# Will this change to a Trainium2 kernel pass its check?

The kernel runs 3 model parts in a row (sdxl, openelm, qwen317) on the 8 cores of one Trainium2 chip. It is written with Tile and Bass and kept as a source tree under src/, which a build step joins into one file. The check builds it, runs it in the instruction-level simulator with the race detector on, and compares the outputs with a reference. The source before the change passes.

## The change

~~~diff
--- a/src/openelm/hand_over.py
+++ b/src/openelm/hand_over.py
@@ -1,4 +1,3 @@
-from src.common.kernel import Act
 from src.common.order import section
 from src.common.outputs import to_rank_zero
 from src.openelm import qkv
--- a/src/qwen317/ffn.py
+++ b/src/qwen317/ffn.py
@@ -1,7 +1,7 @@
 from src.common.arena import BF16
 from src.common.banks import Banks
 from src.common.consts import vec
-from src.common.exchange import ALL, all_gather, send
+from src.common.exchange import all_gather, send
 from src.common.kernel import Act, Alu
 from src.common.matmul import accumulate, gated
 from src.common.order import section
--- a/src/sdxl/ln1.py
+++ b/src/sdxl/ln1.py
@@ -3,24 +3,17 @@
 from src.common.kernel import Act, Alu
 from src.common.warm import warm
 from src.sdxl.config import EPS
-def stats_dve(s, x, st, bn):
+def stats(s, x, st, bn):
     dve = s.dve
     for i in range(4):
         n = dve.did(dve.eng.bn_stats(out=bn[:, i, :], in_=x[:, 320 * i:320 * i + 320]))
     dve.wait(dve, n)
     return dve.did(dve.eng.bn_aggr(out=st[:, 0:2], in_=bn))
-def stats_act(s, x, st, junk):
-    act = s.act
-    act.wait(act, act.did(act.eng.activation(junk[:, :], x[:, :], Act.Copy, accum_out=st[:, 2:3])))
-    act.wait(act, act.did(act.eng.activation(st[:, 0:1], st[:, 2:3], Act.Copy, scale=-1.0 / 1280)))
-    return act.did(act.eng.activation(junk[:, :], x[:, :], Act.Square, bias=st[:, 0:1], accum_out=st[:, 1:2]))
-def normalize(s, x, xn, st, by_act, n):
-    act, dve = s.act, s.dve
-    r = st[:, 3:4]
-    act.wait(act if by_act else dve, n)
-    act.wait(act, act.did(act.eng.activation(r, st[:, 1:2], Act.Ln, scale=1.0 / 1280 if by_act else 1.0, bias=s.k.eps[EPS])))
-    dve.wait(act, act.did(act.eng.activation(r, r, Act.Exp, scale=-0.5)))
-    return dve.did(dve.eng.tensor_scalar(out=xn[:, :], in0=x[:, :], scalar1=st[:, 0:1], scalar2=r, op0=Alu.add if by_act else Alu.subtract, op1=Alu.mult))
+def rstd(s, st, n):
+    act, r = s.act, st[:, 2:3]
+    act.wait(s.dve, n)
+    act.wait(act, act.did(act.eng.activation(r, st[:, 1:2], Act.Ln, bias=s.k.eps[EPS])))
+    return act.did(act.eng.activation(r, r, Act.Exp, scale=-0.5))
 def turn(s, normed):
     k, t, pe, act, dve = s.k, s.k.t, s.pe, s.act, s.dve
     banks = t.banks("ln1", "turned")
@@ -43,14 +36,19 @@
             ready[kk] = dve, dve.did(dve.eng.tensor_scalar(out=out, in0=src, scalar1=g, scalar2=b, op0=Alu.mult, op1=Alu.add))
     return {kk: ready[kk] for kk in (4, 0, 5, 6, 1, 7, 2, 8, 3, 9)}
 def run(s):
-    t, st = s.k.t, s.k.t["st1"]
+    t, st, dve = s.k.t, s.k.t["st1"], s.dve
     s.act.eng.preload_act_table_set("natural_log_exp_and_others")
     copy = turn_vectors(s, 0, t.bank("ln1", "vectors"))
     warm(s, 10, "ln1")
-    a = stats_dve(s, t["x0"], st[:, 0:4], st[:, 16:40].rearrange("p (a b) -> p a b", b=6))
-    b = stats_act(s, t["x1"], st[:, 4:8], t["junk"])
-    normed = [normalize(s, t["x0"], t["xn0"], st[:, 0:4], False, a)]
-    s.dve.wait(s.dve, copy())
-    normed.append(normalize(s, t["x1"], t["xn1"], st[:, 4:8], True, b))
+    found = [rstd(s, st[:, 4 * j:4 * j + 4], stats(s, t[f"x{j}"], st[:, 4 * j:4 * j + 4], st[:, 8 + 24 * j:32 + 24 * j].rearrange("p (a b) -> p a b", b=6)))
+             for j in range(2)]
+    normed = []
+    for j in range(2):
+        dve.wait(s.act, found[j])
+        normed.append(dve.did(dve.eng.tensor_scalar(out=t[f"xn{j}"][:, :], in0=t[f"x{j}"][:, :], scalar1=st[:, 4 * j:4 * j + 1],
+                                                    scalar2=st[:, 4 * j + 2:4 * j + 3], op0=Alu.subtract, op1=Alu.mult)))
+    copied = copy()
+    dve.wait(dve, copied)
+    s.act.wait(dve, copied)
     return turn(s, normed)
 
--- a/src/sdxl/plan.py
+++ b/src/sdxl/plan.py
@@ -38,7 +38,6 @@
     ("y0R", 166912, [128, 8, 640], BF16, "s_ffn", "e_ffn"),
     *((f"x{j}", 156672 + 2560 * j, [128, 1280], BF16, "setup", "s_self") for j in range(2)),
     *((f"xn{j}", 161792 + 2560 * j, [128, 1280], BF16, "s_self", "s_self") for j in range(2)),
-    ("junk", 146432, [128, 1280], BF16, "s_self", "s_self"),
     ("st1", 132608, [128, 64], F32, "s_self", "s_self"),
     ("st2", 132864, [128, 30], F32, "s_self", "s_self"),
     ("hT", 177152, [128, 10, 256], BF16, "s_self", "s_self"),
--- a/src/sdxl/qkv.py
+++ b/src/sdxl/qkv.py
@@ -30,7 +30,7 @@
             cols = slice(128 * i, 128 * i + m)
             project("q", i, m, HALF, lambda kk: t["s_wq"][:, kk, cols], hT, (dve, act)[i % 2], t["qT"][0:m, i, :], SCALE)
         s.finished(s.pe, "s_wq", "s_wk", "s_wv", "hT", "xn0", "xn1", "ident", "vstage0")
-        s.finished(act, "qT", "hT", "junk", "st1", "vecs0", "epsc", "x1", *k.pair)
+        s.finished(act, "qT", "hT", "st1", "vecs0", "epsc", *k.pair)
         s.finished(dve, "qT", "hT", "st1", "vecs0", "x0", "x1", "xn0", "xn1", *k.pair)
 def exchange(k):
     t = k.t
~~~

## Review

The change moves the statistics of x1 from the scalar engine to the vector engine in src/sdxl/ln1.py and drops the tile junk. What does the present ln1.py order, including turn?

~~~text
$ cat -n src/sdxl/ln1.py | sed -n '1,60p'
1	from src.common.arena import BF16
2	from src.common.consts import turn_vectors, vec
3	from src.common.kernel import Act, Alu
4	from src.common.warm import warm
5	from src.sdxl.config import EPS
6	def stats_dve(s, x, st, bn):
7	    dve = s.dve
8	    for i in range(4):
9	        n = dve.did(dve.eng.bn_stats(out=bn[:, i, :], in_=x[:, 320 * i:320 * i + 320]))
10	    dve.wait(dve, n)
11	    return dve.did(dve.eng.bn_aggr(out=st[:, 0:2], in_=bn))
12	def stats_act(s, x, st, junk):
13	    act = s.act
14	    act.wait(act, act.did(act.eng.activation(junk[:, :], x[:, :], Act.Copy, accum_out=st[:, 2:3])))
15	    act.wait(act, act.did(act.eng.activation(st[:, 0:1], st[:, 2:3], Act.Copy, scale=-1.0 / 1280)))
16	    return act.did(act.eng.activation(junk[:, :], x[:, :], Act.Square, bias=st[:, 0:1], accum_out=st[:, 1:2]))
17	def normalize(s, x, xn, st, by_act, n):
18	    act, dve = s.act, s.dve
19	    r = st[:, 3:4]
20	    act.wait(act if by_act else dve, n)
21	    act.wait(act, act.did(act.eng.activation(r, st[:, 1:2], Act.Ln, scale=1.0 / 1280 if by_act else 1.0, bias=s.k.eps[EPS])))
22	    dve.wait(act, act.did(act.eng.activation(r, r, Act.Exp, scale=-0.5)))
23	    return dve.did(dve.eng.tensor_scalar(out=xn[:, :], in0=x[:, :], scalar1=st[:, 0:1], scalar2=r, op0=Alu.add if by_act else Alu.subtract, op1=Alu.mult))
24	def turn(s, normed):
25	    k, t, pe, act, dve = s.k, s.k.t, s.pe, s.act, s.dve
26	    banks = t.banks("ln1", "turned")
27	    views = [b.bitcast(BF16).rearrange("p (k n) -> p k n", k=4) for b in banks]
28	    turned, ready = {}, {}
29	    for j in range(2):
30	        pe.wait(dve, normed[j])
31	        for kk in range(10):
32	            inst = pe.eng.transpose(views[kk // 4][:, kk % 4, 128 * j:128 * j + 128], t[f"xn{j}"][:, 256 * (kk // 2) + kk % 2:256 * (kk // 2) + 256:2], t["ident"][:, :])
33	            if kk % 4 == 3 or kk == 9:
34	                turned[kk // 4] = pe.did(inst)
35	    for kk in range(10):
36	        out, src = t["hT"][:, kk, :], views[kk // 4][:, kk % 4, :]
37	        g, b = (vec(k, name, 5 * (kk % 2) + kk // 2) for name in ("sdxl_g_a", "sdxl_b_a"))
38	        if kk < 4:
39	            act.wait(pe, turned[kk // 4])
40	            ready[kk] = act, act.did(act.eng.activation(out, src, Act.Identity, bias=b, scale=g))
41	        else:
42	            dve.wait(pe, turned[kk // 4])
43	            ready[kk] = dve, dve.did(dve.eng.tensor_scalar(out=out, in0=src, scalar1=g, scalar2=b, op0=Alu.mult, op1=Alu.add))
44	    return {kk: ready[kk] for kk in (4, 0, 5, 6, 1, 7, 2, 8, 3, 9)}
45	def run(s):
46	    t, st = s.k.t, s.k.t["st1"]
47	    s.act.eng.preload_act_table_set("natural_log_exp_and_others")
48	    copy = turn_vectors(s, 0, t.bank("ln1", "vectors"))
49	    warm(s, 10, "ln1")
50	    a = stats_dve(s, t["x0"], st[:, 0:4], st[:, 16:40].rearrange("p (a b) -> p a b", b=6))
51	    b = stats_act(s, t["x1"], st[:, 4:8], t["junk"])
52	    normed = [normalize(s, t["x0"], t["xn0"], st[:, 0:4], False, a)]
53	    s.dve.wait(s.dve, copy())
54	    normed.append(normalize(s, t["x1"], t["xn1"], st[:, 4:8], True, b))
55	    return turn(s, normed)
~~~

The diff also removes junk from src/sdxl/plan.py and from the finished list in qkv.py. Which tiles does plan.py place near bytes 132608, 146432 and 156672, and between which names such as setup and s_self do they live?

~~~text
$ cat -n src/sdxl/plan.py | sed -n '1,75p'
1	from src.common.arena import F32, BF16
2	BANKS = {
3	    "ln1": [("turned", (0, 1, 2), ()), ("vectors", (7,), ()), ("spare", (6,), ())],
4	    "qkv": [("spare", (6,), ()), ("k", (4, 5, 6), ("spare",)), ("v", (7, 0), ()), ("q", (1, 2, 3), ())],
5	    "attn": [("scores", (0, 1), ()), ("turned", (2, 3), ()), ("mixed", (4, 5, 6), ()), ("spare", (7,), ())],
6	    "cross_kv": [("rows", (0, 1, 2, 3), ()), ("mem", (6, 7), ()), ("rows2", (4, 5, 6, 7), ("mem",)), ("product", (4,), ("rows2",))],
7	    "rows": [("sums", (0, 1), ()), ("small", (2,), ()), ("turned", (3,), ()), ("vectors", (7,), ()), ("spare", (6,), ())],
8	    "cross": [("queries", (4, 5), ()), ("keys_turned", (7, 6), ()), ("queries_turned", (6,), ("keys_turned",)), ("scores", (0, 1, 2), ()),
9	              ("turned", (4, 5, 3), ("queries",)), ("spare", (7,), ("keys_turned",)),
10	              ("mixed", (6, 7), ("keys_turned", "queries_turned", "spare")), ("next", (0, 1), ("scores",))],
11	    "ffn": [("spare", (7,), ()), ("ring", tuple(range(8)), ("spare",))],
12	    "sum": [("sums", (6, 7), ()), ("spare", (4,), ())],
13	}
14	REGIONS = [
15	    ("s_wq", 0, [128, 10, 320], BF16, "setup", "s_self"),
16	    ("s_wk", 6400, [128, 10, 320], BF16, "setup", "s_self"),
17	    ("s_wv", 12800, [128, 10, 320], BF16, "setup", "s_self"),
18	    ("s_wckv", 19200, [128, 2, 16, 160], BF16, "setup", "s_ckv"),
19	    ("s_wo", 29440, [128, 12, 1280], BF16, "setup", "s_oproj"),
20	    ("s_wcq", 60160, [128, 10, 1280], BF16, "setup", "s_cq"),
21	    ("s_wco", 85760, [128, 10, 1280], BF16, "setup", "s_rows"),
22	    ("s_wg", 0, [128, 10, 640], BF16, "s_mix", "s_ffn"),
23	    ("s_wu", 12800, [128, 10, 640], BF16, "s_mix", "s_ffn"),
24	    ("s_wdn", 111360, [128, 5, 1280], BF16, "s_mix", "s_ffn"),
25	    ("permS", 130304, [128, 128], BF16, "setup", "e_in"),
26	    ("stl", 132352, [128, 20], F32, "s_rows", "s_rows"),
27	    ("resid", 133376, [128, 640], F32, "s_oproj", "end"),
28	    ("rows6", 166912, [2, 6, 640], BF16, "setup", "s_rows"),
29	    ("row_down", 135936, [2, 640], BF16, "setup", "e_in"),
30	    ("norm4", 161792, [128, 4, 640], BF16, "s_ckv", "s_rows"),
31	    ("xg", 199680, [128, 640], F32, "s_rows", "s_rows"),
32	    ("mixR", 139776, [128, 3, 256], BF16, "s_ckv", "s_rows"),
33	    ("ckR", 141312, [128, 8, 160], BF16, "s_ckv", "s_rows"),
34	    ("cvR", 143872, [128, 8, 160], BF16, "s_ckv", "s_rows"),
35	    ("h3Ra", 146432, [128, 8, 320], BF16, "s_ag", "s_ffn"),
36	    ("h3Rb", 151552, [128, 8, 320], BF16, "s_ag", "s_ffn"),
37	    ("rsR", 156672, [128, 8, 640], BF16, "s_rs", "e_in"),
38	    ("y0R", 166912, [128, 8, 640], BF16, "s_ffn", "e_ffn"),
39	    *((f"x{j}", 156672 + 2560 * j, [128, 1280], BF16, "setup", "s_self") for j in range(2)),
40	    *((f"xn{j}", 161792 + 2560 * j, [128, 1280], BF16, "s_self", "s_self") for j in range(2)),
41	    ("junk", 146432, [128, 1280], BF16, "s_self", "s_self"),
42	    ("st1", 132608, [128, 64], F32, "s_self", "s_self"),
43	    ("st2", 132864, [128, 30], F32, "s_self", "s_self"),
44	    ("hT", 177152, [128, 10, 256], BF16, "s_self", "s_self"),
45	    ("qT", 187392, [128, 3, 256], BF16, "s_self", "s_self"),
46	    ("kTo", 188928, [128, 3, 256], BF16, "s_self", "s_self"),
47	    ("kTr", 190464, [128, 3, 256], BF16, "s_self", "s_self"),
48	    ("vo", 192000, [128, 2, 320], BF16, "s_self", "s_self"),
49	    ("vr", 193280, [128, 2, 320], BF16, "s_self", "s_self"),
50	    ("P", 194560, [128, 4, 512], BF16, "s_self", "s_self"),
51	    ("PT", 198656, [128, 2, 4, 256], BF16, "s_self", "s_self"),
52	    ("mixS", 202752, [128, 8, 3, 32], BF16, "setup", "s_ckv"),
53	    ("xr", 204800, [128, 640], BF16, "setup", "s_oproj"),
54	    ("mem", 111360, [128, 2048], BF16, "setup", "s_ckv"),
55	    ("memT", 115456, [128, 16, 128], BF16, "s_ckv", "s_ckv"),
56	    ("ckvS", 146432, [128, 320], BF16, "s_ckv", "s_ckv"),
57	    ("ckT", 179712, [128, 10, 128], BF16, "s_rows", "s_rows"),
58	    ("c_xn", 182272, [128, 640], BF16, "s_rows", "s_rows"),
59	    ("h2T", 183552, [128, 10, 64], BF16, "s_rows", "s_rows"),
60	    ("cq", 184832, [128, 640], BF16, "s_rows", "s_rows"),
61	    ("cqT", 186112, [128, 10, 64], BF16, "s_rows", "s_rows"),
62	    ("cmT", 187392, [128, 10, 64], BF16, "s_rows", "s_rows"),
63	    ("cP", 194560, [128, 10, 128], BF16, "s_rows", "s_rows"),
64	    ("cPT", 197120, [128, 10, 128], BF16, "s_rows", "s_rows"),
65	    ("stc", 132864, [128, 32], F32, "s_rows", "s_rows"),
66	    ("f_xn", 177152, [128, 640], BF16, "s_rows", "s_rows"),
67	    ("h3S", 178432, [128, 10, 64], BF16, "s_rows", "s_ag"),
68	    ("hid", 187392, [128, 5, 512], BF16, "s_ffn", "s_ffn"),
69	    ("gel", 192512, [128, 2, 512], BF16, "s_ffn", "s_ffn"),
70	    *((f"rsS{m}", 194560 + 2560 * m, [128, 1280], BF16, "s_ffn", "s_rs") for m in range(4)),
71	    ("y0", 204800, [128, 640], BF16, "e_in", "e_ffn"),
72	]
~~~

The diff takes junk and x1 out of the act list of finished in src/sdxl/qkv.py. What surrounds that list, and what does the section use and wait for?

~~~text
$ cat -n src/sdxl/qkv.py | sed -n '1,60p'
1	from src.common.exchange import to_sibling
2	from src.common.matmul import accumulate
3	from src.common.order import section
4	from src.common.warm import warm
5	from src.sdxl import ln1
6	from src.sdxl.config import HALF, HEADS, SCALE, SLOTS
7	def run(k):
8	    t = k.t
9	    with section(k, "qkv") as s:
10	        act, dve, pool = s.act, s.dve, s.pool
11	        s.finished(pool, "kTo")
12	        pool.did(pool.eng.memset(t["kTo"][64:128, 2, :], 0.0))
13	        ready = ln1.run(s)
14	        warm(s, 2, "qkv")
15	        hT = lambda kk: t["hT"][:, kk, :]
16	        def project(what, i, m, n, lhs, rhs, lane, out, scale=None):
17	            ps = t.bank("qkv", what, i)[0:m, 0:n]
18	            lane.take(s.pe, accumulate(s, ps, lhs, rhs, ready, ready=ready), out, ps, scale)
19	        for i, m in enumerate(SLOTS):
20	            cols = slice(128 * i, 128 * i + m)
21	            project("k", i, m, HALF, lambda kk: t["s_wk"][:, kk, cols], hT, (act, dve)[i % 2], t["kTo"][0:m, i, :])
22	        s.ready(act, act.n, t["kTo"])
23	        s.ready(dve, dve.n, t["kTo"])
24	        for j in range(2):
25	            project("v", j, 128, 64 * HEADS, lambda kk: t["hT"][:, kk, 128 * j:128 * j + 128], lambda kk: t["s_wv"][:, kk, :],
26	                    (dve, act)[j], t["vo"][:, j, :])
27	        s.ready(act, act.n, t["vo"])
28	        s.ready(dve, dve.n, t["vo"])
29	        for i, m in enumerate(SLOTS):
30	            cols = slice(128 * i, 128 * i + m)
31	            project("q", i, m, HALF, lambda kk: t["s_wq"][:, kk, cols], hT, (dve, act)[i % 2], t["qT"][0:m, i, :], SCALE)
32	        s.finished(s.pe, "s_wq", "s_wk", "s_wv", "hT", "xn0", "xn1", "ident", "vstage0")
33	        s.finished(act, "qT", "hT", "junk", "st1", "vecs0", "epsc", "x1", *k.pair)
34	        s.finished(dve, "qT", "hT", "st1", "vecs0", "x0", "x1", "xn0", "xn1", *k.pair)
35	def exchange(k):
36	    t = k.t
37	    to_sibling(k, "siblings", [(t["kTr"], t["kTo"]), (t["vr"], t["vo"])])
~~~

The diff removes the import of Act from openelm/hand_over.py and ALL from qwen317/ffn.py. Where in src/ do the names junk and ALL and the imports of Act appear?

~~~text
$ grep -rnE '\bjunk\b|\bALL\b|hand_over|import.*Act|def finished|"x1"|xn1' src
src/main.py:5:from src.openelm import attn as e_attn, ffn as e_ffn, hand_over, loads as e_loads, plan as e_plan, qkv as e_qkv, tables
src/main.py:47:        hand_over.finish(k)
src/main.py:50:            hand_over.run(k)
src/main.py:54:        hand_over.send_out(k)
src/main.py:63:        hand_over.store_out(k)
src/sdxl/cross.py:3:from src.common.kernel import Act, Alu, AX
src/sdxl/plan.py:41:    ("junk", 146432, [128, 1280], BF16, "s_self", "s_self"),
src/sdxl/ffn.py:5:from src.common.kernel import Act
src/sdxl/qkv.py:32:        s.finished(s.pe, "s_wq", "s_wk", "s_wv", "hT", "xn0", "xn1", "ident", "vstage0")
src/sdxl/qkv.py:33:        s.finished(act, "qT", "hT", "junk", "st1", "vecs0", "epsc", "x1", *k.pair)
src/sdxl/qkv.py:34:        s.finished(dve, "qT", "hT", "st1", "vecs0", "x0", "x1", "xn0", "xn1", *k.pair)
src/sdxl/ln1.py:3:from src.common.kernel import Act, Alu
src/sdxl/ln1.py:12:def stats_act(s, x, st, junk):
src/sdxl/ln1.py:14:    act.wait(act, act.did(act.eng.activation(junk[:, :], x[:, :], Act.Copy, accum_out=st[:, 2:3])))
src/sdxl/ln1.py:16:    return act.did(act.eng.activation(junk[:, :], x[:, :], Act.Square, bias=st[:, 0:1], accum_out=st[:, 1:2]))
src/sdxl/ln1.py:51:    b = stats_act(s, t["x1"], st[:, 4:8], t["junk"])
src/sdxl/ln1.py:54:    normed.append(normalize(s, t["x1"], t["xn1"], st[:, 4:8], True, b))
src/qwen317/ffn.py:4:from src.common.exchange import ALL, all_gather, send
src/qwen317/ffn.py:5:from src.common.kernel import Act, Alu
src/common/quarter.py:2:from src.common.kernel import Act, Alu
src/common/outputs.py:1:from src.common.exchange import ALL
src/common/outputs.py:12:    with k.tc.collective(replica_groups=ALL, shared_outs=[dst[:]], sems=1, stream=name) as cc:
src/common/order.py:35:    def finished(self, lane, *tensors):
src/common/fold.py:2:from src.common.kernel import Act, Alu
src/common/exchange.py:4:ALL = [list(range(8))]
src/common/exchange.py:10:    with k.tc.collective(replica_groups=ALL, shared_outs=acquire, sems=1) as cc:
src/common/exchange.py:18:    with k.tc.collective(replica_groups=ALL, shared_outs=acquire, sems=1) as cc:
src/common/exchange.py:27:        with k.tc.collective(replica_groups=ALL, shared_outs=[dst for dst, _ in pairs], sems=len(pairs)) as cc:
src/common/exchange.py:39:    with k.tc.collective(replica_groups=ALL, shared_outs=[dst[:] for dst, _ in pairs], sems=len(pairs), stream=name) as cc:
src/common/softmax.py:1:from src.common.kernel import Act, Alu, AX
src/openelm/hand_over.py:1:from src.common.kernel import Act
src/openelm/ffn.py:3:from src.common.kernel import Act
src/openelm/qkv.py:3:from src.common.kernel import Act, Alu, AX
~~~

The statistics scratch of the new code spans floats 8 to 56 of 64 in st1, and normed now precedes copy on the vector engine. How do section, finished, ready and the lanes create waits and counts in src/common/order.py?

~~~text
$ cat -n src/common/order.py | sed -n '1,80p'
1	from contextlib import contextmanager
2	from concourse import mybir
3	class Lane:
4	    def __init__(self, name, eng, sem):
5	        self.name, self.eng, self.sem = name, eng, sem
6	        self.start()
7	    def start(self):
8	        self.n, self.seen = 0, {}
9	    def did(self, inst):
10	        inst.then_inc(self.sem, 1)
11	        self.n += 1
12	        return self.n
13	    def wait(self, lane, n=None):
14	        n = lane.n if n is None else n
15	        if self.seen.get(lane.name, 0) < n:
16	            self.eng.wait_ge(lane.sem, n)
17	            self.seen[lane.name] = n
18	    def copy(self, out, src, scale=None):
19	        if self.name == "act":
20	            return self.did(self.eng.copy(out, src) if scale is None else self.eng.activation(out, src, mybir.ActivationFunctionType.Copy, scale=scale))
21	        if scale is None:
22	            return self.did(self.eng.tensor_copy(out, src))
23	        return self.did(self.eng.tensor_scalar(out=out, in0=src, scalar1=scale, scalar2=None, op0=mybir.AluOpType.mult))
24	    def take(self, pe, n, out, src, scale=None):
25	        self.wait(pe, n)
26	        return self.copy(out, src, scale)
27	class Section:
28	    def __init__(self, k, done):
29	        self.k, self.done, self.last = k, done, []
30	        self.pe, self.act, self.dve, self.pool = (k.lanes[n] for n in ("pe", "act", "dve", "pool"))
31	        for lane in k.lanes.values():
32	            lane.start()
33	    def ready(self, lane, n, *tensors):
34	        self.done.setdefault((lane.sem, n), []).extend(t[:] for t in tensors)
35	    def finished(self, lane, *tensors):
36	        self.last.append((lane, [self.k.t[t] if isinstance(t, str) else t for t in tensors]))
37	    def close(self):
38	        for lane, tensors in self.last:
39	            self.ready(lane, lane.n, *tensors)
40	@contextmanager
41	def section(k, name):
42	    done = {}
43	    with k.tc.tile_critical(name=name, done=done):
44	        s = Section(k, done)
45	        yield s
46	        s.close()
~~~

The imports show vec and turn_vectors in src/common/consts.py. What does that file hold ahead of the copy?

~~~text
$ cat -n src/common/consts.py | sed -n '1,70p'
1	from src.common.arena import F32, BF16
2	from src.common.kernel import Alu
3	VECTORS = {"sdxl_g_a": (0, 5, 256, 2), "sdxl_b_a": (0, 5, 256, 2), "sdxl_b_gate": (1, 5, 128, 1), "sdxl_b_up": (1, 5, 128, 1),
4	           "openelm_g_a": (1, 4, 384, 3), "openelm_g_m": (1, 4, 384, 3), "qwen317_g_m": (1, 4, 512, 4)}
5	def places(group):
6	    out, a, b = {}, 0, 0
7	    for name, (g, rows, width, tiles) in VECTORS.items():
8	        if g == group:
9	            out[name] = (a, b)
10	            a, b = a + width, b + rows * tiles
11	    return out
12	REGIONS = [
13	    ("ident", 130048, [128, 128], BF16, "setup", "end"),
14	    ("pair2", 130560, [128, 128], F32, "setup", "end"),
15	    ("pair4", 131072, [128, 128], F32, "setup", "end"),
16	    ("vecs0", 131584, [128, 20], F32, "s_self", "s_self"),
17	    ("vecs1", 131680, [128, 50], F32, "s_rows", "end"),
18	    ("vstage0", 209152, [5, 512], BF16, "setup", "s_self"),
19	    ("vstage1", 206080, [5, 1536], BF16, "setup", "s_rows"),
20	    ("epsc", 211904, [128, 2], F32, "setup", "end"),
21	    ("lanes2", 132096, [2, 128], BF16, "setup", "e_in"),
22	    ("identf", 211968, [128, 128], F32, "setup", "end"),
23	]
24	def make(s):
25	    t, pool = s.k.t, s.pool
26	    identf = t["identf"]
27	    s.k.eps = {}
28	    n = pool.did(pool.eng.memset(identf[:, :], 1.0))
29	    for i, e in enumerate((1e-5, 1e-6)):
30	        s.k.eps[e] = t["epsc"][:, i:i + 1]
31	        pool.did(pool.eng.memset(s.k.eps[e], e))
32	    pool.wait(pool, n)
33	    pool.wait(pool, pool.did(pool.eng.affine_select(out=identf[:, :], in_=identf[:, :], pattern=[[-1, 128]], compare_op=Alu.is_equal, fill=0.0,
34	                                                    base=0, channel_multiplier=1)))
35	    pool.did(pool.eng.tensor_copy(t["ident"][:, :], identf[:, :]))
36	    pool.did(pool.eng.memset(t["mixS"][:], 0.0))
37	    lanes = t["lanes2"]
38	    n = pool.did(pool.eng.memset(lanes[:], 1.0))
39	    for sign, base in ((1, 0), (-1, 63)):
40	        pool.wait(pool, n)
41	        n = pool.did(pool.eng.affine_select(out=lanes[:], in_=lanes[:], pattern=[[sign, 128]], compare_op=Alu.is_ge, fill=0.0, base=base, channel_multiplier=-64 * sign))
42	    s.finished(pool, identf, t["ident"], t["epsc"], t["mixS"], lanes)
43	def make_pairs(s):
44	    t, pool = s.k.t, s.pool
45	    identf, pair2, pair4 = t["identf"], t["pair2"], t["pair4"]
46	    do = lambda inst: pool.wait(pool, pool.did(inst))
47	    do(pool.eng.tensor_tensor(out=pair2[:, 0:64], in0=identf[:, 0:64], in1=identf[:, 64:128], op=Alu.add))
48	    do(pool.eng.tensor_tensor(out=pair4[:, 0:32], in0=pair2[:, 0:32], in1=pair2[:, 32:64], op=Alu.add))
49	    do(pool.eng.tensor_scalar(out=pair2[:, 0:64], in0=pair2[:, 0:64], scalar1=0.5, scalar2=None, op0=Alu.mult))
50	    pool.did(pool.eng.tensor_copy(pair2[:, 64:128], pair2[:, 0:64]))
51	    for q in range(1, 4):
52	        pool.did(pool.eng.tensor_copy(pair4[:, 32 * q:32 * q + 32], pair4[:, 0:32]))
53	    s.finished(pool, identf, pair2, pair4)
54	def make_orders(s):
55	    t, pool = s.k.t, s.pool
56	    identf = t["identf"]
57	    pool.did(pool.eng.tensor_copy(t["permS"][:, :].rearrange("p (c m t) -> p c m t", c=2, m=4), identf[:, :].rearrange("p (m c t) -> p c m t", m=4, c=2)))
58	    pool.did(pool.eng.tensor_copy(t["permE"][:, :].rearrange("p (q m t) -> p q m t", q=4, m=2), identf[:, :].rearrange("p (m q t) -> p q m t", m=2, q=4)))
59	    pool.did(pool.eng.tensor_copy(t["pickQ"][:, :].rearrange("p (q t) -> p q t", q=4), identf[:, :].rearrange("p (q e) -> p q e", q=4)[:, :, 0:16]))
60	    s.finished(pool, identf, t["permS"], t["permE"], t["pickQ"])
61	def small_loads(k, group):
62	    out, stage = [], k.t[f"vstage{group}"]
63	    for name, (a, _) in places(group).items():
64	        _, rows, width, _ = VECTORS[name]
65	        out.append((stage, stage[0:rows, a:a + width], k.ins[name].rearrange("(r n) -> r n", r=rows)))
66	    return out
67	def turn_vectors(s, group, bank):
68	    t, ps, last = s.k.t, bank.bitcast(BF16), 0
69	    for name, (a, b) in places(group).items():
70	        _, rows, width, tiles = VECTORS[name]
~~~

The plan gives offsets with two further names, such as setup and s_self. How does the placement in src/common/arena.py treat them?

~~~text
$ cat -n src/common/arena.py | sed -n '1,80p'
1	from concourse import mybir
2	F32, BF16 = mybir.dt.float32, mybir.dt.bfloat16
3	SLAB = 212480
4	SIZE = {F32: 4, BF16: 2}
5	class Arena:
6	    def __init__(self, nc, steps):
7	        self.nc, self.steps, self.regions, self.at, self.uses = nc, steps, [], {}, {}
8	        slab = nc.alloc_sbuf_tensor("arena", [128, SLAB // 4], F32)
9	        self.base = nc.lookup_mloc(slab).addr
10	        self.pair = [nc.alloc_psum_tensor(f"pair{i}", [128, 2, 512], F32) for i in range(4)]
11	    def plan_banks(self, table):
12	        for stage, uses in table.items():
13	            taken = {}
14	            for use, banks, leaving in uses:
15	                for other, theirs in taken.items():
16	                    assert other in leaving or not set(banks) & set(theirs), f"{stage}: {use} takes banks of {other}"
17	                taken[use] = banks
18	            self.uses[stage] = taken
19	    def banks(self, stage, use):
20	        return [self.pair[q // 2][:, q % 2, :] for q in self.uses[stage][use]]
21	    def bank(self, stage, use, i=0):
22	        return self.banks(stage, use)[i]
23	    def pair_of(self, stage, use, i=0):
24	        a, b = self.uses[stage][use][2 * i:2 * i + 2]
25	        assert a % 2 == 0 and b == a + 1
26	        return self.pair[a // 2]
27	    def place(self, name, offset, shape, dtype, first, last):
28	        size = SIZE[dtype]
29	        for n in shape[1:]:
30	            size *= n
31	        a, b = self.steps.index(first), self.steps.index(last)
32	        assert a <= b and name not in self.at, f"{name}: {first} comes after {last}, or a name used twice"
33	        assert offset % 32 == 0 and offset + size <= SLAB, f"{name}: [{offset}, {offset + size}) does not fit"
34	        for other, lo, hi, c, d in self.regions:
35	            clash = offset < hi and lo < offset + size and a <= d and c <= b
36	            assert not clash, f"{name} and {other} share bytes while both are live"
37	        self.regions.append((name, offset, offset + size, a, b))
38	        self.at[name] = self.nc.alloc_sbuf_tensor_at(name, list(shape), dtype, offset=self.base + offset)
39	    def place_all(self, table):
40	        for row in table:
41	            self.place(*row)
42	    def __getitem__(self, name):
43	        return self.at[name]
~~~

The grep showed calls of hand_over in src/main.py. In what order do the steps s_self, s_ckv and the ones before them come?

~~~text
$ cat -n src/main.py | sed -n '1,80p'
1	from src.common import consts, setup
2	from src.common.kernel import Kernel
3	from src.common.order import section
4	from src.common.stream import Stream
5	from src.openelm import attn as e_attn, ffn as e_ffn, hand_over, loads as e_loads, plan as e_plan, qkv as e_qkv, tables
6	from src.qwen317 import ffn as q_ffn, intake as q_intake, loads as q_loads, plan as q_plan
7	from src.sdxl import attn, cross_kv, ffn, loads as s_loads, plan as s_plan, qkv, rows
8	STEPS = ["setup", "s_self", "s_ckv", "s_mix", "s_oproj", "s_cq", "s_rows", "s_ag", "s_ffn", "s_rs", "e_in", "e_kv", "e_attn", "e_ag", "e_ffn", "e_rs",
9	         "q_in", "q_ag", "q_ffn", "q_rs", "q_sum", "end"]
10	ALL8, FOUR = ("core_a", "core_b", "hbm"), ("core_a", "core_b")
11	def input_shard_spec():
12	    spec = {n: (None, FOUR) for n in ("sdxl_w_q", "sdxl_w_k", "sdxl_w_v")}
13	    for n in ("sdxl_w_ck", "sdxl_w_cv", "sdxl_w_gate", "sdxl_w_up", "openelm_w_gate", "openelm_w_up", "qwen317_w_gate", "qwen317_w_up"):
14	        spec[n] = (None, ALL8)
15	    for n in ("sdxl_w_down", "openelm_w_down", "qwen317_w_down"):
16	        spec[n] = (ALL8, None)
17	    return spec | {"sdxl_b_gate": (ALL8,), "sdxl_b_up": (ALL8,)}
18	def tile_stack_sdxl_openelm_qwen317_kernel(tc, ins, outs):
19	    k = Kernel(tc, ins, outs, STEPS)
20	    t = k.t
21	    for table in (consts.REGIONS, s_plan.REGIONS, e_plan.REGIONS, q_plan.REGIONS):
22	        t.place_all(table)
23	    for table in (s_plan.BANKS, e_plan.BANKS, q_plan.BANKS):
24	        t.plan_banks(table)
25	    stream = Stream(k, s_loads.loads(k) | e_loads.loads(k) | q_loads.loads(k))
26	    with tc.manual_schedule():
27	        stream.go("x", "qkv")
28	        stream.go("mem", "wo", "wcq0")
29	        setup.load_first(k)
30	        with section(k, "constants") as s:
31	            consts.make(s)
32	        qkv.run(k)
33	        qkv.exchange(k)
34	        setup.load(k)
35	        attn.run(k)
36	        attn.exchange(k)
37	        stream.go("wcq1", hold=["mixR"])
38	        cross_kv.run(k)
39	        cross_kv.exchange(k)
40	        stream.go("wco", "gate", "up", hold=["ckR", "cvR"])
41	        rows.run(k)
42	        ffn.gather(k)
43	        setup.burst(k, "small_tables", k.pool, tables.small_loads(k))
44	        stream.go("down", "e_qkv", "e_wo", "e_down", hold=["h3Ra", "h3Rb"])
45	        ffn.run(k)
46	        ffn.exchange(k)
47	        hand_over.finish(k)
48	        stream.go("e_up", hold=["rsR"])
49	        with e_qkv.exchange(k):
50	            hand_over.run(k)
51	        stream.go("q_down", hold=["kvR"])
52	        e_attn.run(k)
53	        e_ffn.gather(k)
54	        hand_over.send_out(k)
55	        stream.go("q_gate0", "q_gate1", "q_up0", hold=["e_hR"])
56	        e_ffn.run(k)
57	        e_ffn.exchange(k)
58	        stream.go("q_up1", hold=["e_rsR"])
59	        q_intake.run(k)
60	        q_ffn.gather(k)
61	        q_intake.send_out(k)
62	        stream.hold("q_hR")
63	        hand_over.store_out(k)
64	        q_intake.store_out(k)
65	        q_ffn.run(k)
66	        q_ffn.exchange(k)
67	        q_ffn.finish(k)
~~~

For order.py, waits are greater-or-equal counts of a lane per section, and arena.py lets place refuse tiles that share bytes while both are live. The vector copy lies past line 70. How does turn_vectors wait and count, in the rest of the file?

~~~text
$ cat -n src/common/consts.py | sed -n '67,100p'
67	def turn_vectors(s, group, bank):
68	    t, ps, last = s.k.t, bank.bitcast(BF16), 0
69	    for name, (a, b) in places(group).items():
70	        _, rows, width, tiles = VECTORS[name]
71	        for i in range(tiles):
72	            col = b + rows * i
73	            inst = s.pe.eng.transpose(ps[:, 8 * last:8 * last + rows], t[f"vstage{group}"][0:rows, a + i:a + width:tiles], t["ident"][0:rows, 0:rows])
74	            last += 1
75	    m = s.pe.did(inst)
76	    def copy():
77	        s.dve.wait(s.pe, m)
78	        n, last = 0, 0
79	        for name, (a, b) in places(group).items():
80	            _, rows, width, tiles = VECTORS[name]
81	            src = ps[:, 8 * last:8 * (last + tiles)].rearrange("p (i n) -> p i n", n=8)[:, :, 0:rows]
82	            n = s.dve.did(s.dve.eng.tensor_copy(t[f"vecs{group}"][:, b:b + rows * tiles].rearrange("p (i n) -> p i n", n=rows), src))
83	            last += tiles
84	        return n
85	    return copy
86	def vec(k, name, i=0, n=1):
87	    group = VECTORS[name][0]
88	    col = places(group)[name][1]
89	    return k.t[f"vecs{group}"][:, col + i:col + i + n]
~~~

The removed import stands in line 1 of src/openelm/hand_over.py. Does any line of that file use Act?

~~~text
$ cat -n src/openelm/hand_over.py | sed -n '1,60p'
1	from src.common.kernel import Act
2	from src.common.order import section
3	from src.common.outputs import to_rank_zero
4	from src.openelm import qkv
5	from src.openelm.rows import intake
6	from src.sdxl import ffn
7	def finish(k):
8	    t = k.t
9	    with section(k, "sdxl_sum") as s:
10	        s.act.eng.preload_act_table_set("natural_log_exp_and_others")
11	        ffn.finish(s)
12	        s.finished(s.pe, k.pair[2], t["ident"], t["rsR"], t["identf"], t["permS"], t["resid"], t["lanes2"], t["row_down"])
13	        s.finished(s.act, t["y0"], k.pair[3])
14	        s.finished(s.dve, t["y0"], k.pair[3])
15	def run(k):
16	    t = k.t
17	    with section(k, "sdxl_to_openelm") as s:
18	        n = qkv.project(s, intake(s))
19	        qkv.turn(s, qkv.rotate(s, n))
20	        s.finished(s.pe, *(t[x] for x in ("ident", "pair4", "y0", "e_hT", "e_wq", "e_wkv", "e_rot", "e_xn", "ste")), *k.pair)
21	        s.finished(s.act, *(t[x] for x in ("e_xn", "ste", "epsc", "e_q5")), *k.pair)
22	        s.finished(s.dve, *(t[x] for x in ("e_xn", "ste", "vecs1", "e_hT", "resid", "e_q5", "e_rot", "e_sq", "e_tmp", "e_tab", "e_qT")), *k.pair)
23	        s.finished(s.pool, *(t[x] for x in ("e_q5", "e_tmp", "e_tab")))
24	def send_out(k):
25	    to_rank_zero(k, "y0", k.t["y0R"], k.t["y0"])
26	def store_out(k):
27	    t = k.t
28	    out = k.outs[0].rearrange("(h r u) (c f) -> c h u r f", h=2, r=8, c=2)
29	    for c in range(2):
30	        for h in range(2):
31	            rows = slice(64 * c + 32 * h, 64 * c + 32 * h + 32)
32	            k.sp.dma_start(out=out[c, h], in_=t["y0R"][rows])
~~~

The projections wait for hT through accumulate with the ready map. Which counts does accumulate in src/common/matmul.py make the tensor engine wait for before it writes a bank?

~~~text
$ cat -n src/common/matmul.py | sed -n '1,50p'
1	from src.common.kernel import Alu
2	def accumulate(s, ps, lhs, rhs, steps, first=True, last=True, ready=None):
3	    steps = list(steps)
4	    for i in steps:
5	        if ready:
6	            s.pe.wait(*ready[i])
7	        inst = s.pe.eng.matmul(ps, lhs(i), rhs(i), start=first and i == steps[0], stop=last and i == steps[-1])
8	    return s.pe.did(inst) if last else None
9	def gated(s, banks, gate, up, tmp, free, out, func, gate_bias=None, up_bias=None):
10	    act, dve, (gq, gp, g), (uq, up_, u) = s.act, s.dve, gate, up
11	    act.wait(s.pe, g)
12	    act.wait(dve, free)
13	    a = act.did(act.eng.activation(tmp, gp, func, **({} if gate_bias is None else dict(bias=gate_bias))))
14	    dve.wait(s.pe, u)
15	    dve.wait(act, a)
16	    if up_bias is None:
17	        n = dve.did(dve.eng.tensor_tensor(out=out, in0=up_, in1=tmp, op=Alu.mult))
18	    else:
19	        n = dve.did(dve.eng.scalar_tensor_tensor(out=out, in0=up_, scalar=up_bias, in1=tmp, op0=Alu.add, op1=Alu.mult))
20	    if banks:
21	        banks.read(gq, act, a)
22	        banks.read(uq, dve, n)
23	    return n
24	def partial_sums(s, banks, lhs, w, steps, ready, tiles, lanes):
25	    for m, out in enumerate(tiles):
26	        used = {}
27	        for n, a in enumerate(range(0, out.shape[-1], 512)):
28	            width = min(512, out.shape[-1] - a)
29	            q, ps = banks.take()
30	            c = accumulate(s, ps[:, 0:width], lambda i: lhs(i, m), lambda i: w(i)[:, a:a + width], steps, ready=ready)
31	            lane = lanes[n % len(lanes)]
32	            used[lane.name] = banks.read(q, lane, lane.take(s.pe, c, out[:, a:a + width], ps[:, 0:width]))
33	        for lane, c in used.values():
34	            s.ready(lane, c, out)
~~~

Neither removed import has another use: hand_over.py shows no Act in its lines and ALL stands in qwen317/ffn.py at line 4 only.

## Verdict

1. The change moves the x1 statistics from act to dve, drops junk, and places both normalizations ahead of copy().
2. Memory: bn scratch takes st1 floats 8-31 and 32-55 of 64; results take 0-7. place() in arena.py refuses tiles that share bytes while both are live. ckvS and h3Ra at 146432 open after s_self, so removing junk only frees bytes. Act no longer reads x1; the dve list still has it.
3. Statistics: bn_aggr waits for its fourth bn_stats. Ln waits for bn_aggr, Exp for Ln, and dve for Exp, which also orders bn_aggr before the dve read of st.
4. vecs0, the weightiest risk: before, copy() preceded normed[1], so the act reads were ordered through pe.wait(dve, normed[1]) and turned. That chain no longer covers the copy. Now s.act.wait(dve, copied) and dve.wait(dve, copied) do, on the count of the last of two tensor_copy.
5. Bank 7: the v projection overwrites the vectors. accumulate waits for ready[4], a dve count above copied, before the first k matmul, so pe is behind the copy.
6. Deadlock: dve waits for act Exp, act for bn_aggr; copy waits for pe's turn_vectors count, issued before any pe wait on dve. No cycle.
7. Values: both halves use mean, variance, subtract and multiply with eps unscaled. Neither removed import is used. Lane counts only rise in the section.

Forecast: passes.

## The check

~~~text
tile_stack_sdxl_openelm_qwen317.py: 40 modules, 1569 lines
Relative error of output 0 in the simulator: 4.839e-03
Relative error of output 1 in the simulator: 6.199e-03
Relative error of output 2 in the simulator: 7.310e-03
1 passed
~~~

## What the pass rests on

The check passed with relative errors 4.839e-03, 6.199e-03 and 7.310e-03, so no hazard fired. The new wait of act on the vector copy weighs most, as normed[1] no longer covers copy(). Does the race detector report vecs0 once that wait alone is taken away?

s.act.wait(dve, copied) in run of src/sdxl/ln1.py orders the act reads of vecs0, the bias and scale of the four Identity activations in turn, behind the two tensor_copy of the vector engine. Without it act waits for turned, whose pe transposes wait for normed[1], a vector count that now lies before the copies. The dve wait on itself stays and orders dve alone. The copies likely finish in time by luck, so the race detector should report an unordered write and read of vecs0.

~~~diff
--- a/src/sdxl/ln1.py
+++ b/src/sdxl/ln1.py
@@ -49,6 +49,5 @@
                                                     scalar2=st[:, 4 * j + 2:4 * j + 3], op0=Alu.subtract, op1=Alu.mult)))
     copied = copy()
     dve.wait(dve, copied)
-    s.act.wait(dve, copied)
     return turn(s, normed)
 
~~~

Data race: the race detector should stop the run with a RaceCondition on vecs0, between a tensor_copy of the vector engine and an activation of the scalar engine that reads its bias or scale.

~~~text
tile_stack_sdxl_openelm_qwen317.py: 40 modules, 1568 lines
E   concourse.bass_interp.WorkerRaceCondition: Worker process crashed during simulation: 1 (exit code 1), 2 (exit code 1), 3 (exit code 1), 4 (exit code 1), 5 (exit code 1), 6 (exit code 1), 7 (exit code 1), 8 (exit code 1)
E   Worker 1 raised bass_rust.RaceCondition: Single-core race (core 0)
E   READ(timed_kernel/vecs0_104) without proper synchronization with prior op WRITE(timed_kernel/vecs0_104) which is DVE instruction #14, but this READ is only synchronized with DVE instructions through #12.
E   Prior Instruction I-337 : DVE TensorCopy out=[dt.float32@timed_kernel/vecs0_104_set+10:[[20, 128], [1, 10]]] in=[dt.bfloat16@pair3_set+1040:[[2048, 128], [8, 2], [1, 5]]]  update:S[lane_dve]++1 layer=timed_kernel
E   Current Instruction I-362 : ACT Activation wait:S[lane_pe]>=5 out=[dt.bfloat16@timed_kernel/hT_141_set:[[2560, 128], [1, 256]]] in=[dt.bfloat16@pair0_set:[[2048, 128], [1, 256]], dt.float32@timed_kernel/vecs0_104_set+10:[[20, 128], [1, 1]], dt.float32@timed_kernel/vecs0_104_set:[[20, 128], [1, 1]], 0] func=ActivationFunctionType.Identity  update:S[lane_act]++1 layer=timed_kernel
E   Prior WRITE AP: PhysicalAccessPattern(ap=[[20, 128], [1, 10]], offset=10, dtype=dt.float32, dynamic_ap_info=None, memref='timed_kernel/vecs0_104', memsetref='timed_kernel/vecs0_104_set', shape_register=None, bass_ap=None)
E   Current READ AP: PhysicalAccessPattern(ap=[[20, 128], [1, 1]], offset=10, dtype=dt.float32, dynamic_ap_info=None, memref='timed_kernel/vecs0_104', memsetref='timed_kernel/vecs0_104_set', shape_register=None, bass_ap=None)
E   Shadow view of prior WRITE:65
E   Shadow view of current READ:108
E   Prior Instruction Traceback:
E     File "test_sim_stack_sdxl_openelm_qwen317.py", line 1161, in test_tile_stack_sdxl_openelm_qwen317
E       _rtest()
E     File "test_sim_stack_sdxl_openelm_qwen317.py", line 867, in test_tile_stack_sdxl_openelm_qwen317
E       _ret = tile_stack_sdxl_openelm_qwen317_kernel(tc, ins, outs)
E     File "src/main.py:32, in tile_stack_sdxl_openelm_qwen317_kernel
E       sdxl_qkv__run(k)
E     File "src/sdxl/qkv.py:13, in sdxl_qkv__run
E       ready = sdxl_ln1__run(s)
E     File "src/sdxl/ln1.py:50, in sdxl_ln1__run
E       copied = copy()
E     File "src/common/consts.py:82, in copy
E       n = s.dve.did(s.dve.eng.tensor_copy(t[f"vecs{group}"][:, b:b + rows * tiles].rearrange("p (i n) -> p i n", n=rows), src))
E   Current Instruction Traceback:
E     File "test_sim_stack_sdxl_openelm_qwen317.py", line 1161, in test_tile_stack_sdxl_openelm_qwen317
E       _rtest()
E     File "test_sim_stack_sdxl_openelm_qwen317.py", line 867, in test_tile_stack_sdxl_openelm_qwen317
E       _ret = tile_stack_sdxl_openelm_qwen317_kernel(tc, ins, outs)
E     File "src/main.py:32, in tile_stack_sdxl_openelm_qwen317_kernel
E       sdxl_qkv__run(k)
E     File "src/sdxl/qkv.py:13, in sdxl_qkv__run
E       ready = sdxl_ln1__run(s)
E     File "src/sdxl/ln1.py:52, in sdxl_ln1__run
E       return sdxl_ln1__turn(s, normed)
E     File "src/sdxl/ln1.py:33, in sdxl_ln1__turn
E       ready[kk] = act, act.did(act.eng.activation(out, src, common_kernel__Act.Identity, bias=b, scale=g))
E   caused by RuntimeError: in instruction I-362: OpDebugInfo(OpDebugInfoData { op_name: None, tensorizer_id: None, filename: Some("tile_stack_sdxl_openelm_qwen317.py"), lineno: Some(1302), bass_funcname: Some("sdxl_ln1__turn"), kernel_name: Some("test_tile_stack_sdxl_openelm_qwen317:timed_kernel"), 
E   (The other workers' errors are in this exception's `raised`, and on stderr.)
1 failed
~~~

## Why

In src/sdxl/ln1.py the change issues copy(), the two tensor_copy into vecs0, after both normalizations, so pe.wait(dve, normed[1]) in turn no longer covers it. The line s.act.wait(dve, copied) in run orders the scalar engine's Identity activations, which read bias and scale from vecs0, behind the copies. With that line the check passed. Without it worker 1 raised RaceCondition: the activation was synchronized with DVE only through #12, while a tensor_copy into vecs0 was #14. The runs do not isolate the other parts, such as the st1 scratch or the bank 7 order. In the source before the change and in the version that passed, the activations were ordered behind the copies, there through normed[1], here through copied; with neither covering them, the race detector reported vecs0.

Read before the verdict: src/sdxl/ln1.py:1-60, src/sdxl/plan.py:1-75, src/sdxl/qkv.py:1-60, src/common/order.py:1-80, src/common/consts.py:1-70, src/common/arena.py:1-80, src/main.py:1-80, src/common/consts.py:67-100, src/openelm/hand_over.py:1-60, src/common/matmul.py:1-50.
